# Will this change to a Trainium2 kernel pass its check?

The kernel runs 3 model parts in a row (pythia1b, helium, granmoe) on the 8 cores of one Trainium2 chip. It is written with Tile and Bass and kept as a source tree under src/, which a build step joins into one file. The check builds it, runs it in the instruction-level simulator with the race detector on, and compares the outputs with a reference. The source before the change passes.

## The change

~~~diff
--- a/src/granmoe/project.py
+++ b/src/granmoe/project.py
@@ -1,19 +1,23 @@
 from src.common.exchange import arrival
 from src.common.kit import ALU
 from src.common.norms import inverse_root
-from src.common.shapes import CORES, P
+from src.common.shapes import CORES, HALF, P
 from src.granmoe.config import PAIRS, PAST, SEQS, TILES, WIDTH
 def by_group(ap):
     return ap.rearrange("p g (r a) -> p r a g", a=2)
 def clear(k):
     k.pool.memset(k.a["g_x"], 0.0)
     k.cleared = k.settle("pool", k.pool.memset(k.a["g_mix"], 0.0))
+def keep_residual(k):
+    for j in range(2):
+        k.kept = k.done("pool", k.pool.tensor_copy(k.a["y_last"][:, j], k.a[f"recv_y{j}"][:, 0:4, HALF - SEQS :]))
 def inputs(k, bank):
     k.bank(bank)
+    k.hold(k.pe, k.kept)
     out = k.a.f32(bank, P, TILES * SEQS)
     for j in range(2):
         lane = out.rearrange("p (i j t) -> p j i t", i=4, j=2)[:, j]
-        k.pe.matmul(lane, k.a["ident"], k.a[f"recv_y{j}"][:, 0:4, 168:192], start=j == 0, stop=False, skip_group_check=True)
+        k.pe.matmul(lane, k.a["ident"], k.a["y_last"][:, j], start=j == 0, stop=False, skip_group_check=True)
     k.hold(k.pe, arrival(k, "x"))
     for r in range(CORES):
         last = k.pe.matmul(out, k.a["ident"], k.a["recv_x"][:, r, :], start=False, stop=r == CORES - 1, skip_group_check=True)
--- a/src/helium/plan.py
+++ b/src/helium/plan.py
@@ -17,7 +17,8 @@
     ("send_x", "const", 5632, (P, 192), BF16, "hdown", "decode"),
     ("recv_h0", "act", 27648, (P, 8, HALF), BF16, "hdown", "decode"),
     ("recv_h1", "act", 30720, (P, 8, HALF), BF16, "hdown", "decode"),
-    ("recv_x", "w1", 22528, (P, 8, 192), BF16, "hdown", "decode"),
+    ("recv_x", "act", 6144, (P, 8, 192), BF16, "hdown", "decode"),
+    ("y_last", "const", 6016, (P, 2, 4, 24), BF16, "gate_up", "decode"),
     ("own_h", "act", 14336, (P, 2, HALF), BF16, "decode", "decode"),
     ("piece_h", "w1", 25600, (96, 2, OWN), BF16, "decode", "decode"),
     ("rows_h0", "w1", 0, (96, 2048), BF16, "hdown", "final"),
--- a/src/pythia1b/plan.py
+++ b/src/pythia1b/plan.py
@@ -26,8 +26,8 @@
     ("send_b", "act", 21504, (P, TILES, HALF), BF16, "down_b", "down_a"),
     ("recv_b0", "act", 27648, (P, 8, HALF), BF16, "front", "down_a"),
     ("recv_b1", "act", 30720, (P, 8, HALF), BF16, "front", "down_a"),
-    ("recv_y0", "act", 6144, (P, 8, HALF), BF16, "down_b", "decode"),
-    ("recv_y1", "act", 9216, (P, 8, HALF), BF16, "down_b", "decode"),
+    ("recv_y0", "act", 6144, (P, 8, HALF), BF16, "down_b", "gate_up"),
+    ("recv_y1", "act", 9216, (P, 8, HALF), BF16, "down_b", "gate_up"),
     ("send_early", "w1", 56832, (P, TILES, EARLY), BF16, "down_b", "hdown"),
     ("recv_early", "act", 16896, (P, 8, 2 * EARLY), BF16, "down_b", "hdown"),
     ("send_late", "w1", 26624, (P, TILES, LATE), BF16, "hdown", "decode"),
--- a/src/schedule.py
+++ b/src/schedule.py
@@ -60,19 +60,20 @@
     k.stream.feed(rest, arrival(k, "y1"), sent(k, "y1"), k.keys_read)
     second.down_early(k, range(0, 16, 2))
     second.send_early(k)
+    project.keep_residual(k)
     prepare.load_library(k)
     h_body.squares(k, 0)
     h_body.squares(k, 1)
 def layer_two(k):
     h_body.inputs(k)
+    exchange.signal(k, "read", k.kept, *k.squared, k.h_in_ready[1, 7])
     h_body.gate_and_up(k)
     exchange.signal(k, "gated", k.gate_up_done)
     prepare.clear_parts(k)
     h_body.down_first(k)
-    gated = arrival(k, "gated")
+    exchange.gather(k, "x", k.a["send_x"], k.a["recv_x"], k.shared, arrival(k, "read"))
     jobs = [row_transfer(k.a["piece_b"][:, n, :], k.a["rows_b"][:, n]) for n in range(2)]
-    exchange.to_root(k, [exchange.Job("rows_b", jobs, (*k.pieces_b, gated))])
-    exchange.gather(k, "x", k.a["send_x"], k.a["recv_x"], k.shared, gated)
+    exchange.to_root(k, [exchange.Job("rows_b", jobs, (*k.pieces_b, arrival(k, "gated")))])
     h_body.early_rows(k)
     take(h_body.down_lane(k, 0))
     h_body.send_lane(k, 0)
~~~

## Review

The diff moves recv_x onto the bytes of recv_y0 and copies the last columns of recv_y0 and recv_y1 into y_last in keep_residual. This look at src/schedule.py, around the changed hunk, asks which calls stand before and after keep_residual, and which semaphore waits surround it.

~~~text
$ cat -n src/schedule.py | sed -n '30,109p'
30	    with k.open("final"):
31	        g_finish.fold(k, 1)
32	        exchange.all_sent(k)
33	    store.decoded(k)
34	def stored(k, rows, out):
35	    with k.open(rows) as section:
36	        store.rows_landed(k, section, rows)
37	    out(k)
38	def layer_one(k):
39	    for sp_half, act_half in zip(load.prompt(k, 0), load.prompt(k, 1)):
40	        k.stream.load(k.sp, *sp_half)
41	        k.stream.load(k.act, *act_half)
42	    vectors.load_gains(k)
43	    vectors.load_small(k)
44	    k.stream.feed(load.projections(k) + load.up(k) + load.out(k))
45	    vectors.load_own(k)
46	    k.stream.feed(g_load.projections(k) + g_load.past(k, "k_past", "k_past"))
47	    prompt.front(k)
48	    prompt.projections(k)
49	    k.stream.feed(h_load.gate(k) + h_load.up_low(k), k.k_filled)
50	    prompt.attention_and_up(k)
51	    k.hold(k.pool, k.softmax_done)
52	    project.clear(k)
53	    second.up_first_half(k)
54	    k.stream.feed(h_load.up_high(k), k.up_done)
55	    second.down_second_half(k)
56	    second.turn_keys(k)
57	    k.folded_b = [second.gather_half_b(k, lane) for lane in range(2)][-1]
58	    prepare.repeat_keys(k)
59	    rest = h_load.down(k) + g_load.past(k, "v_past", "v_stage") + g_load.output(k)
60	    k.stream.feed(rest, arrival(k, "y1"), sent(k, "y1"), k.keys_read)
61	    second.down_early(k, range(0, 16, 2))
62	    second.send_early(k)
63	    prepare.load_library(k)
64	    h_body.squares(k, 0)
65	    h_body.squares(k, 1)
66	def layer_two(k):
67	    h_body.inputs(k)
68	    h_body.gate_and_up(k)
69	    exchange.signal(k, "gated", k.gate_up_done)
70	    prepare.clear_parts(k)
71	    h_body.down_first(k)
72	    gated = arrival(k, "gated")
73	    jobs = [row_transfer(k.a["piece_b"][:, n, :], k.a["rows_b"][:, n]) for n in range(2)]
74	    exchange.to_root(k, [exchange.Job("rows_b", jobs, (*k.pieces_b, gated))])
75	    exchange.gather(k, "x", k.a["send_x"], k.a["recv_x"], k.shared, gated)
76	    h_body.early_rows(k)
77	    take(h_body.down_lane(k, 0))
78	    h_body.send_lane(k, 0)
79	    exchange.to_root(k, [exchange.Job("rows_early", [row_transfer(k.a["piece_early"], k.a["rows_early"])], (k.piece_early,))])
80	    prepare.sort_values(k)
81	def layer_three(k):
82	    lane_1 = h_body.down_lane(k, 1)
83	    take(lane_1, 2)
84	    g_body.decode(k, lane_1)
85	    second.send_late(k, k.late_parts, arrival(k, "gated"))
86	    g_body.late_rows(k)
87	    z = exchange.Job("z", [(lambda rank: k.a["recv_z"][:, rank, :], k.a["g_part"])], (k.part_z,), from_root=False)
88	    rows = [exchange.Job(f"rows_h{n}", [row_transfer(k.a["piece_h"][:, n, :], k.a[f"rows_h{n}"])], (k.pieces_h[n],), from_root=False) for n in range(2)]
89	    late = exchange.Job("rows_late", [row_transfer(k.a["piece_late"], k.a["rows_late"])], (*k.pieces_late,), from_root=False)
90	    exchange.to_root(k, [*rows, z, late])
~~~

The diff puts keep_residual after send_early and before load_library. In the lines listed, arrival y1 is named at line 60, for the feed stream; none of them names a hold of the pool on it. Following exchange.signal, gather and arrival from the diff, this look at src/common/exchange.py asks how signals are counted, who waits on them, and how the send of each name is ordered.

~~~text
$ cat -n src/common/exchange.py | sed -n '1,80p'
1	from typing import NamedTuple
2	from concourse.libnrt import PhysicalAddress
3	from concourse.replica_groups import get_dma_mask_from_physical, logical_to_physical_core_id
4	from src.common.order import Mark
5	from src.common.shapes import CORES, OWN
6	NODE_CORES, ALL_ENGINES = 128, 16
7	class Port:
8	    def __init__(self, k, name):
9	        self.arrived, self.sent = (k.tc.alloc_semaphore(f"{kind}_{name}") for kind in ("arrived", "sent"))
10	        self.total, self.own = 0, k.pool.remote_dma_broadcast_local_sem_inc
11	def _open(k, name, after):
12	    port = k.ports[name] = Port(k, name)
13	    k.hold(k.pool, *after)
14	    return port
15	def _send(k, name, out, in_, after, **pattern):
16	    port = _open(k, name, after)
17	    inst = k.pool.remote_dma_broadcast_einops(out, in_, port.arrived, port.sent, **pattern)
18	    port.total = inst.ins.remote_sem_inc()
19	class Job(NamedTuple):
20	    name: str
21	    transfers: list
22	    after: tuple
23	    from_root: bool = True
24	def to_root(k, jobs):
25	    ports = [Port(k, job.name) for job in jobs]
26	    for port, job in zip(ports, jobs):
27	        senders = range(0 if job.from_root else 1, CORES)
28	        port.total, port.own = sum(_engines(r) for r in senders) * len(job.transfers), ALL_ENGINES * len(job.transfers)
29	        k.ports[job.name] = port
30	    for arm in k.pool.switch_core_id(n=NODE_CORES):
31	        rank = arm.logical % CORES
32	        root = PhysicalAddress.from_phys(logical_to_physical_core_id(arm.logical - rank))
33	        mask = get_dma_mask_from_physical(arm.pa.phys, root.phys)
34	        assert mask.bit_count() == _engines(rank)
35	        for port, job in zip(ports, jobs):
36	            for mark in job.after:
37	                k.pool.wait_ge(mark.sem, mark.value)
38	            sent = 0
39	            if rank or job.from_root:
40	                for to, source in job.transfers:
41	                    k.pool.remote_dma(to(rank), source, port.arrived, port.sent, root.pnc, root.rid, mask)
42	                    sent += _engines(rank)
43	            if rank:
44	                k.pool.sem_inc(port.arrived, port.total)
45	            if sent < port.own:
46	                k.pool.sem_inc(port.sent, port.own - sent)
47	def all_sent(k):
48	    for name in k.ports:
49	        k.hold(k.pool, sent(k, name))
50	def _engines(rank):
51	    return ALL_ENGINES if rank < CORES // 2 else 8
52	def arrival(k, name):
53	    return Mark(k.ports[name].arrived, k.ports[name].total, None)
54	def sent(k, name):
55	    return Mark(k.ports[name].sent, k.ports[name].own, None)
56	def signal(k, name, *after):
57	    port = _open(k, name, after)
58	    inst = k.pool.remote_sem_update_broadcast(port.arrived, port.sent)
59	    port.total = inst.ins.remote_sem_inc()
60	def scatter(k, name, send, recv, *after):
61	    _send(k, name, recv, send, after, rearrange="R p S t -> S p R t")
62	def lane_of(ap, lane):
63	    return ap.rearrange("p (i j) t -> p j i t", j=2)[:, lane]
64	def both_lanes(ap):
65	    return ap.rearrange("p (i j) t -> p i (j t)", j=2)
66	def gather(k, name, mine, every, *after):
67	    _send(k, name, every, mine, after, repeat="R p f -> S p R f")
68	def row_transfer(piece, rows):
69	    return lambda rank: rows[:, rank * OWN : (rank + 1) * OWN], piece
~~~

exchange.py lines 52-59 showed signal holding the pool on its marks and then broadcasting, with arrival giving the count. Hazards to close: recv_x on recv_y0 bytes, readers of recv_y0 or recv_y1 after the read signal, keep_residual before y1 lands, y_last sharing const bytes, a pool order that blocks. Which lines name these tiles and marks anywhere in src?

~~~text
$ grep -rnE 'recv_y|recv_x|y_last|squared|h_in_ready|send_x|"y1"|"y0"|f"y\{|k\.shared|pieces_b|gate_up_done' src
src/schedule.py:21:        section.finish("w_gate h_up_lo h_up_hi", k.gate_up_done)
src/schedule.py:60:    k.stream.feed(rest, arrival(k, "y1"), sent(k, "y1"), k.keys_read)
src/schedule.py:69:    exchange.signal(k, "gated", k.gate_up_done)
src/schedule.py:74:    exchange.to_root(k, [exchange.Job("rows_b", jobs, (*k.pieces_b, gated))])
src/schedule.py:75:    exchange.gather(k, "x", k.a["send_x"], k.a["recv_x"], k.shared, gated)
src/common/kit.py:17:        self.loaded, self.ports, self.squared = {}, {}, ()
src/pythia1b/norm.py:21:    squared = squares_on_act(k, sums, x[:, 1, :], k.a["junk"])
src/pythia1b/norm.py:24:    k.hold(k.act, squared)
src/pythia1b/plan.py:29:    ("recv_y0", "act", 6144, (P, 8, HALF), BF16, "down_b", "decode"),
src/pythia1b/plan.py:30:    ("recv_y1", "act", 9216, (P, 8, HALF), BF16, "down_b", "decode"),
src/pythia1b/second.py:33:    exchange.gather(k, f"y{lane}", k.a["own_b"][:, lane, :], k.a[f"recv_y{lane}"], folded, arrival(k, f"part_b{lane}"))
src/pythia1b/second.py:39:    exchange.scatter(k, "part_early", both_lanes(k.a["send_early"]), k.a["recv_early"], k.now("act"), arrival(k, "y1"))
src/granmoe/body.py:14:    squared = project.inputs(k, 6)
src/granmoe/body.py:17:    project.root(k, 7, squared)
src/granmoe/project.py:16:        k.pe.matmul(lane, k.a["ident"], k.a[f"recv_y{j}"][:, 0:4, 168:192], start=j == 0, stop=False, skip_group_check=True)
src/granmoe/project.py:19:        last = k.pe.matmul(out, k.a["ident"], k.a["recv_x"][:, r, :], start=False, stop=r == CORES - 1, skip_group_check=True)
src/granmoe/project.py:26:def root(k, bank, squared):
src/granmoe/project.py:28:    k.hold(k.pe, squared)
src/granmoe/prepare.py:41:    k.hold(k.pool, k.gate_up_done)
src/granmoe/prepare.py:44:    k.hold(k.dve, k.loaded["v_stage"], k.gate_up_done)
src/helium/down.py:20:        k.shared = k.done(name, copy(k.a["send_x"][:, 24 * d : 24 * d + 24], out[:, FIRST:]))
src/helium/body.py:11:    k.h_in_ready = {}
src/helium/body.py:27:            k.pieces_b = to_rows(k, k.a["own_b"], halves, 7, ("dve", "dve"), k.folded_b)
src/helium/body.py:33:    k.gate_up_done = k.now("pe")
src/helium/norm.py:8:    k.hold(k.dve, arrival(k, f"y{lane}"))
src/helium/norm.py:10:        y, gain = k.a[f"recv_y{lane}"][:, i, :], k.a["gains"][:, GAIN_H + 2 * i + lane : GAIN_H + 2 * i + lane + 1]
src/helium/norm.py:11:        k.h_in_ready[lane, i] = k.done("dve", k.dve.tensor_scalar(k.a[f"h_in{lane}"][:, i, :], y, gain, None, ALU.mult))
src/helium/norm.py:13:    k.hold(k.act, arrival(k, f"y{lane}"), *free)
src/helium/norm.py:14:    k.squared += (k.done("act", k.act.activation(k.a["h_sq"][:, lane], k.a[f"recv_y{lane}"], ACT.Square)),)
src/helium/norm.py:17:    k.hold(k.dve, *k.squared)
src/helium/plan.py:17:    ("send_x", "const", 5632, (P, 192), BF16, "hdown", "decode"),
src/helium/plan.py:20:    ("recv_x", "w1", 22528, (P, 8, 192), BF16, "hdown", "decode"),
src/helium/gate_up.py:16:    k.hold(k.pe, k.h_in_ready[lane, i], loaded)
~~~

The grep showed recv_y0 and recv_y1 are read in helium/norm.py and project.py, and gathered at second.py:33; part_early is scattered at second.py:39 after arrival y1. It did not show a pool wait on y0. From these lines, this look at second.py asks how each y lane is sent, and which arrivals the pool has passed before keep_residual.

~~~text
$ cat -n src/pythia1b/second.py | sed -n '1,60p'
1	from src.common import exchange
2	from src.common.exchange import arrival, both_lanes, lane_of
3	from src.common.shapes import EARLY, HALF
4	from src.granmoe import prepare
5	from src.pythia1b import finish, mlp
6	RESIDUAL_BANK = 1
7	KEY_BANKS = (0, 2, 3, 4)
8	EARLY_TOKENS, LATE_TOKENS = slice(0, EARLY), slice(EARLY, HALF)
9	def up_first_half(k):
10	    for f, bank in enumerate((4, 5, 1, 6, 7, 0, 2, 3)):
11	        mlp.gelu(k, f, 0, bank, mlp.up(k, f, 0, bank))
12	    k.up_done = k.now("pe")
13	    for _ in prepare.fold_weights(k):
14	        pass
15	    k.weights_folded = k.now("dve")
16	def down_second_half(k):
17	    for lane in range(2):
18	        for i in range(8):
19	            d = 2 * i + lane
20	            mlp.down_tiles(k, [d], 1, slice(0, HALF), 4 + i % 4, k.a["send_b"][:, d : d + 1, :])
21	        exchange.scatter(k, f"part_b{lane}", lane_of(k.a["send_b"], lane), k.a[f"recv_b{lane}"], k.now("act"))
22	        if lane == 0:
23	            k.opened_b = finish.residual(k, "b", RESIDUAL_BANK)
24	def turn_keys(k):
25	    transposed = [prepare.transpose_keys(k, group, bank) for group, bank in enumerate(KEY_BANKS)]
26	    k.hold(k.dve, k.weights_folded)
27	    k.hold(k.act, k.weights_folded)
28	    for group, bank in enumerate(KEY_BANKS):
29	        prepare.keep_keys(k, group, bank, transposed[group], ("dve", "act")[group % 2])
30	    k.keys_made = (k.now("dve"), k.now("act"))
31	def gather_half_b(k, lane):
32	    folded = finish.fold_b(k, lane, RESIDUAL_BANK, k.opened_b)
33	    exchange.gather(k, f"y{lane}", k.a["own_b"][:, lane, :], k.a[f"recv_y{lane}"], folded, arrival(k, f"part_b{lane}"))
34	    return folded
35	def down_early(k, tiles):
36	    for d in tiles:
37	        mlp.down_tiles(k, [d, d + 1], 0, EARLY_TOKENS, (5, 6, 7, 4)[d // 2 % 4], k.a["send_early"][:, d : d + 2, :])
38	def send_early(k):
39	    exchange.scatter(k, "part_early", both_lanes(k.a["send_early"]), k.a["recv_early"], k.now("act"), arrival(k, "y1"))
40	def down_late(k, banks):
41	    for n, bank in enumerate(banks):
42	        d = 4 * n
43	        yield from mlp.down_steps(k, range(d, d + 4), 0, LATE_TOKENS, bank, k.a["send_late"][:, d : d + 4, :], step=2)
44	def send_late(k, *after):
45	    exchange.scatter(k, "part_late", both_lanes(k.a["send_late"]), k.a["recv_late"], *after)
46	    k.down_done = k.now("pe")
~~~

second.py line 33 gathers y0 and then y1, and line 39 holds the pool on arrival y1 before part_early; no pool wait on arrival y0 appears in these lines, so keep_residual's read of recv_y0 is an open hazard. From the diff's k.done and k.hold, this look at src/common/kit.py asks what each waits on and whether tiles get dependency tracking by themselves.

~~~text
$ cat -n src/common/kit.py | sed -n '1,80p'
1	from itertools import islice
2	from concourse import mybir
3	from src.common.order import ENGINES, Bank, Count, Section, hold
4	from src.common.stream import Stream
5	ALU = mybir.AluOpType
6	ACT = mybir.ActivationFunctionType
7	class Kit:
8	    def __init__(self, tc, arena, ins, outs):
9	        self.tc, self.nc, self.a, self.ins, self.outs = tc, tc.nc, arena, ins, outs
10	        self.pe, self.act, self.dve = tc.nc.tensor, tc.nc.scalar, tc.nc.vector
11	        self.pool, self.sp = tc.nc.gpsimd, tc.nc.sync
12	        self.counts = {name: Count(self, "count_" + name) for name in ENGINES}
13	        self.banks = [Bank(b) for b in range(8)]
14	        self.section, self.seen = None, {}
15	        self.stream = Stream(self)
16	        self.small = {name: Count(self, "small_" + name, step=16) for name in ("gains", "trig", "biases", "rest")}
17	        self.loaded, self.ports, self.squared = {}, {}, ()
18	    def all_counts(self):
19	        return [*self.counts.values(), *self.stream.slots, *self.small.values()]
20	    def open(self, name, ends=("pe", "act", "dve")):
21	        return Section(self, name, ends)
22	    def hold(self, engine, *marks):
23	        hold(self, engine, marks)
24	    def done(self, engine, inst):
25	        return self.counts[engine].mark(inst)
26	    def settle(self, engine, inst):
27	        mark = self.done(engine, inst)
28	        self.hold(getattr(self, engine), mark)
29	        return mark
30	    def now(self, engine):
31	        return self.counts[engine].now()
32	    def bank(self, number):
33	        self.hold(self.pe, *self.banks[number].free)
34	        self.banks[number].free = ()
35	    def release(self, number, *marks):
36	        self.banks[number].free += marks
37	def take(steps, n=99):
38	    for _ in islice(steps, n):
39	        pass
~~~

kit.py lines 22-29 showed that hold and done carry explicit marks, with no tracking seen there. From the y_last row at const 6016 and the recv_x row at act 6144, this look asks which other rows of const and act can share those bytes or live spans.

~~~text
$ grep -rnE '"const", (5[0-9]{3}|6[0-9]{3}|[0-4]?[0-9]{1,3}|7[0-9]{3}),|"act", ([0-9]{1,4}),|k\.open\(|section\.finish|SECTIONS|"const":' src
src/schedule.py:13:    with k.open("constants", ends=("pool",)):
src/schedule.py:16:    with k.open("stack") as section:
src/schedule.py:20:        section.finish("x w_v w_q w_k h_a h_m", k.up_done)
src/schedule.py:21:        section.finish("w_gate h_up_lo h_up_hi", k.gate_up_done)
src/schedule.py:23:        section.finish("rows_early", k.piece_early)
src/schedule.py:24:        section.finish("rows_h0 rows_h1", k.own_rows)
src/schedule.py:30:    with k.open("final"):
src/schedule.py:35:    with k.open(rows) as section:
src/common/arena.py:7:ZONES = {"const": (0, 6656), "w1": (6656, 61568), "w2": (68224, 32768), "w3": (100992, 40960), "act": (141952, 70400)}
src/common/consts.py:9:    ("ident", "const", 1856, (P, P), BF16, "front", "final"),
src/common/consts.py:10:    ("ones", "const", 2112, (P, P), BF16, "front", "final"),
src/common/consts.py:11:    ("causal", "const", 2368, (P, P), BF16, "front", "final"),
src/common/consts.py:12:    ("turn", "const", 2624, (64, 64), BF16, "front", "final"),
src/common/consts.py:13:    ("eps", "const", 2752, (P, 1), F32, "front", "final"),
src/common/consts.py:14:    ("eps_ln", "const", 2784, (P, 1), F32, "front", "final"),
src/common/store.py:7:    section.finish(rows, k.done("sp", k.sp.nop()))
src/pythia1b/plan.py:13:    ("hid_b", "act", 0, (P, 8, HALF), BF16, "attend", "down_b"),
src/pythia1b/plan.py:14:    ("hid_a", "act", 3072, (P, 8, HALF), BF16, "up", "decode"),
src/pythia1b/plan.py:15:    ("q_t", "act", 6144, (P, 2, T), BF16, "qk", "attend"),
src/pythia1b/plan.py:16:    ("k_t", "act", 7680, (P, 2, T), BF16, "qk", "attend"),
src/pythia1b/plan.py:17:    ("trig_raw", "act", 9216, (48, 2, 8, 32), BF16, "front", "front"),
src/pythia1b/plan.py:21:    ("probs_t", "act", 9216, (P, 3, T), BF16, "attend", "attend"),
src/pythia1b/plan.py:29:    ("recv_y0", "act", 6144, (P, 8, HALF), BF16, "down_b", "decode"),
src/pythia1b/plan.py:30:    ("recv_y1", "act", 9216, (P, 8, HALF), BF16, "down_b", "decode"),
src/pythia1b/plan.py:35:    ("own_b", "const", 4096, (P, 2, HALF), BF16, "down_b", "decode"),
src/pythia1b/plan.py:36:    ("own_early", "const", 4864, (P, 2, EARLY), BF16, "hdown", "decode"),
src/pythia1b/plan.py:44:    ("gains", "const", 0, (P, 88), F32, "front", "final"),
src/pythia1b/plan.py:45:    ("rows_ln", "const", 4096, (8, 1024), BF16, "front", "front"),
src/pythia1b/plan.py:46:    ("rows_rms", "const", 6144, (12, OWN), BF16, "front", "front"),
src/pythia1b/plan.py:47:    ("rows_qk", "const", 352, (2, OWN), BF16, "front", "front"),
src/pythia1b/plan.py:51:    ("bias", "const", 928, (P, 20), F32, "front", "final"),
src/pythia1b/plan.py:52:    ("stats", "const", 1024, (P, 2, 4, 6), F32, "front", "front"),
src/pythia1b/plan.py:53:    ("moments", "const", 1312, (P, 2, 2), F32, "front", "front"),
src/pythia1b/plan.py:54:    ("norm_scale", "const", 1344, (P, 3), F32, "front", "front"),
src/pythia1b/plan.py:55:    ("act_sums", "const", 1376, (P, 4), F32, "front", "front"),
src/pythia1b/plan.py:56:    ("row_max", "const", 1408, (P, 3, 2), F32, "front", "down_a"),
src/pythia1b/plan.py:57:    ("row_sum", "const", 1440, (P, 3, 2), F32, "front", "down_a"),
src/granmoe/plan.py:19:    ("g_trig", "const", 3264, (P, 2, 32), BF16, "front", "final"),
src/granmoe/plan.py:20:    ("row_trig", "const", 1472, (1, 2, 32), BF16, "front", "front"),
src/granmoe/plan.py:21:    ("parity", "const", 2816, (P, PAIRS, 2, 2), F32, "front", "final"),
(45 lines in all)
~~~

The grep put recv_y0 and recv_y1 at act 6144 and 9216, and rows_rms at const 6144 with span front to front; it cut 5 of 45 lines. From ZONES in arena.py:7 and the y_last row, this look over arena.py and order.py asks: what does a live span do, and is overlap refused?

~~~text
$ grep -rnE '^(class|def|PHASES|STAGES|ORDER|[A-Z_]+ =)|^    (def|for|assert|if|raise|with|return|self)|^        (self|assert|if|for|return|raise|k\.|tile|name|inst|yield|mark)|alloc|release|finish|front' src/common
src/common/warm.py:2:def warm(k, count, bank=0):
src/common/warm.py:4:    for _ in range(count):
src/common/warm.py:5:        k.pe.matmul(k.a.f32(bank, P, P), k.a["ident"], k.a["ones"], start=True, stop=True)
src/common/kit.py:5:ALU = mybir.AluOpType
src/common/kit.py:6:ACT = mybir.ActivationFunctionType
src/common/kit.py:7:class Kit:
src/common/kit.py:8:    def __init__(self, tc, arena, ins, outs):
src/common/kit.py:9:        self.tc, self.nc, self.a, self.ins, self.outs = tc, tc.nc, arena, ins, outs
src/common/kit.py:10:        self.pe, self.act, self.dve = tc.nc.tensor, tc.nc.scalar, tc.nc.vector
src/common/kit.py:11:        self.pool, self.sp = tc.nc.gpsimd, tc.nc.sync
src/common/kit.py:12:        self.counts = {name: Count(self, "count_" + name) for name in ENGINES}
src/common/kit.py:13:        self.banks = [Bank(b) for b in range(8)]
src/common/kit.py:14:        self.section, self.seen = None, {}
src/common/kit.py:15:        self.stream = Stream(self)
src/common/kit.py:16:        self.small = {name: Count(self, "small_" + name, step=16) for name in ("gains", "trig", "biases", "rest")}
src/common/kit.py:17:        self.loaded, self.ports, self.squared = {}, {}, ()
src/common/kit.py:18:    def all_counts(self):
src/common/kit.py:19:        return [*self.counts.values(), *self.stream.slots, *self.small.values()]
src/common/kit.py:20:    def open(self, name, ends=("pe", "act", "dve")):
src/common/kit.py:21:        return Section(self, name, ends)
src/common/kit.py:22:    def hold(self, engine, *marks):
src/common/kit.py:24:    def done(self, engine, inst):
src/common/kit.py:25:        return self.counts[engine].mark(inst)
src/common/kit.py:26:    def settle(self, engine, inst):
src/common/kit.py:27:        mark = self.done(engine, inst)
src/common/kit.py:28:        self.hold(getattr(self, engine), mark)
src/common/kit.py:29:        return mark
src/common/kit.py:30:    def now(self, engine):
src/common/kit.py:31:        return self.counts[engine].now()
src/common/kit.py:32:    def bank(self, number):
src/common/kit.py:33:        self.hold(self.pe, *self.banks[number].free)
src/common/kit.py:34:        self.banks[number].free = ()
src/common/kit.py:35:    def release(self, number, *marks):
src/common/kit.py:36:        self.banks[number].free += marks
src/common/kit.py:37:def take(steps, n=99):
src/common/kit.py:38:    for _ in islice(steps, n):
src/common/arena.py:5:WIDTH = {BF16: 2, F32: 4}
src/common/arena.py:6:PHASES = ("front", "qk", "attend", "up", "down_b", "down_a", "gate_up", "hdown", "decode", "final")
src/common/arena.py:7:ZONES = {"const": (0, 6656), "w1": (6656, 61568), "w2": (68224, 32768), "w3": (100992, 40960), "act": (141952, 70400)}
src/common/arena.py:8:TOTAL = 212736
(265 lines in all)
~~~

arena.py:6 gave the phase order with gate_up before hdown, but the output was cut before order.py, so overlap refusal stays open. second.py:33 sends y0 before y1, and second.py:39 holds the pool on an act mark and on arrival y1, not on arrival y0. Which pages say whether one remote DMA's arrival semaphore orders the data of an earlier remote DMA?

~~~text
$ grep -rnE '(remote|DMA|dma|descriptor|ring|queue).*(in order|FIFO|ordered|unordered|order between|overtake|happens.before|any order|out of order|race)' docs
(library or docs, not printed)
~~~

docs 05-dma-engines.md lines 425 and 520 said that, within one SDMA engine's queue, completion of a later descriptor shows the reads of an earlier one to be over but not its writes, and that a DMA reading another DMA's output should be issued after a wait for the first one's completion semaphore. Earlier grep lines gave arrival of y0 held in norm.py 8 and 13 alone, on dve and act. Does the library's detector also treat two remote transfers as unordered, or give queue order credit?

~~~text
$ grep -rnE '(race|Race|vector.clock|happens).*(dma|DMA|queue|remote|order)|(dma|DMA|remote|queue).*(race.detect|racy|happens|vector.clock)|def .*race' lib/concourse
(library or docs, not printed)
~~~

That search printed nothing on how the detector orders transfers, so this stays open. From h_body.squares and h_body.inputs in the diff's hunk, and pieces_b and h_in_ready in the grep lines of helium/body.py, this look asks where norm.py's y waits are issued relative to keep_residual, and whether down_first or pieces_b can block the moved gather.

~~~text
$ cat -n src/helium/body.py | sed -n '1,60p'
1	from src.common import exchange
2	from src.common.exchange import arrival, sent
3	from src.common.fold import to_rows
4	from src.common.shapes import EARLY
5	from src.helium import down, gate_up, norm
6	from src.pythia1b import finish
7	DOWN_BANKS = (0, 1, 2, 3)
8	def squares(k, lane):
9	    norm.squares(k, lane, sent(k, "part_b0"), sent(k, "part_b1"))
10	def inputs(k):
11	    k.h_in_ready = {}
12	    for lane in range(2):
13	        norm.scale_input(k, lane)
14	    norm.add_squares(k)
15	def gate_and_up(k):
16	    k.joined, k.gated = [None] * 7, [None] * 7
17	    k.act.preload_act_table_set("natural_log_exp_and_others")
18	    filled = gate_up.together(k, (0, 1, 2))
19	    norm.root(k, 1)
20	    k.act.preload_act_table_set("silu_and_others")
21	    gate_up.scale(k, 0, filled)
22	    gate_up.scale(k, 1, filled)
23	    for f in range(4):
24	        gate_up.join(k, f)
25	        if f == 0:
26	            halves = [(slice(96 * n, 96 * n + 96), k.a["piece_b"][:, n, :]) for n in range(2)]
27	            k.pieces_b = to_rows(k, k.a["own_b"], halves, 7, ("dve", "dve"), k.folded_b)
28	        gate_up.scale(k, f + 2, filled if f == 0 else gate_up.single(k, f + 2))
29	    gate_up.join(k, 4)
30	    gate_up.join(k, 5)
31	    gate_up.scale(k, 6, gate_up.single(k, 6))
32	    gate_up.join(k, 6)
33	    k.gate_up_done = k.now("pe")
34	def down_first(k):
35	    for d in range(3):
36	        down.product(k, d, DOWN_BANKS[d], range(6))
37	    opened = finish.residual(k, "early", 4)
38	    for d in range(8):
39	        bank = DOWN_BANKS[d % 4]
40	        down.keep_part(k, d, bank, down.product(k, d, bank, range(6, 7) if d < 3 else range(7)), "act")
41	    k.folded_early = finish.fold_early(k, 4, opened)
42	def down_lane(k, lane):
43	    for n, d in enumerate(range(8 + lane, 16, 2)):
44	        bank = DOWN_BANKS[n % 4]
45	        down.keep_part(k, d, bank, down.product(k, d, bank, range(7)), "dve" if n % 2 else "act")
46	        yield
47	def send_lane(k, lane):
48	    send = exchange.lane_of(k.a["send_h"], lane)
49	    exchange.scatter(k, f"part_h{lane}", send, k.a[f"recv_h{lane}"], k.now("act"), k.now("dve"), arrival(k, "gated"))
50	def early_rows(k):
51	    (k.piece_early,) = to_rows(k, k.a["own_early"], [(slice(0, EARLY), k.a["piece_early"])], 5, ("act",), k.folded_early)
~~~

body.py lines 8-14 put the norm.py y waits in squares and inputs, which schedule.py issues after keep_residual, so the y0 hazard has no close yet; down_first showed no wait on rows_b in body.py lines 34-41. The const rows cut earlier stay open: which helium and granmoe rows lie in const, and does one reach bytes 6016 to 6400?

~~~text
$ grep -rnE '"const", [23456][0-9]{3},.*"(down_b|gate_up|hdown|decode|final)"\)|EARLY =|EARLY, |HALF =|SEQS =|HALF, |overlap' src
src/common/consts.py:10:    ("ones", "const", 2112, (P, P), BF16, "front", "final"),
src/common/consts.py:11:    ("causal", "const", 2368, (P, P), BF16, "front", "final"),
src/common/consts.py:12:    ("turn", "const", 2624, (64, 64), BF16, "front", "final"),
src/common/consts.py:13:    ("eps", "const", 2752, (P, 1), F32, "front", "final"),
src/common/consts.py:14:    ("eps_ln", "const", 2784, (P, 1), F32, "front", "final"),
src/common/shapes.py:5:HALF = 192
src/common/shapes.py:6:EARLY, LATE = 128, 64
src/common/store.py:2:from src.common.shapes import EARLY, HALF
src/common/store.py:13:    _rows(k, k.outs[0][:EARLY, :], k.a["rows_early"])
src/common/store.py:15:    _rows(k, k.outs[0][EARLY:HALF, :], k.a["rows_late"])
src/pythia1b/mlp.py:2:from src.common.shapes import HALF, P, TILES, by_tile
src/pythia1b/mlp.py:7:    return slice(half * HALF, (half + 1) * HALF)
src/pythia1b/plan.py:2:from src.common.shapes import EARLY, HALF, LATE, OWN, P, T, TILES
src/pythia1b/plan.py:35:    ("own_b", "const", 4096, (P, 2, HALF), BF16, "down_b", "decode"),
src/pythia1b/plan.py:36:    ("own_early", "const", 4864, (P, 2, EARLY), BF16, "hdown", "decode"),
src/pythia1b/finish.py:4:from src.common.shapes import CORES, EARLY, HALF, LATE, P
src/pythia1b/finish.py:10:WIDTH = {"b": HALF, "early": EARLY}
src/pythia1b/second.py:3:from src.common.shapes import EARLY, HALF
src/pythia1b/second.py:8:EARLY_TOKENS, LATE_TOKENS = slice(0, EARLY), slice(EARLY, HALF)
src/granmoe/config.py:1:SEQS = 24
src/granmoe/plan.py:19:    ("g_trig", "const", 3264, (P, 2, 32), BF16, "front", "final"),
src/granmoe/plan.py:21:    ("parity", "const", 2816, (P, PAIRS, 2, 2), F32, "front", "final"),
src/granmoe/plan.py:22:    ("pick_new", "const", 3008, (NEW + 1, P), BF16, "front", "final"),
src/granmoe/plan.py:23:    ("g_x", "const", 3392, (P, TILES, PADDED), BF16, "up", "decode"),
src/granmoe/plan.py:34:    ("g_mix", "const", 3904, (P, 16, 2, 2), BF16, "up", "decode"),
src/helium/down.py:1:from src.common.shapes import HALF, P
src/helium/norm.py:4:from src.common.shapes import CORES, HALF, P
src/helium/plan.py:2:from src.common.shapes import HALF, OWN, P, TILES
src/helium/plan.py:17:    ("send_x", "const", 5632, (P, 192), BF16, "hdown", "decode"),
src/helium/finish.py:4:from src.common.shapes import HALF, P
~~~

No printed row reaches const 6016 to 6400 in later phases: own_early and send_x stop short, and rows_rms is a front row, so y_last looks clear. The grep had pointed to docs 05-dma-engines.md lines 423-425 and 520. Does the section from 423 name the rule on writes, the landing of one transfer before another, and what the detector reports?

~~~text
$ cat -n docs/trainium-docs/engines/05-dma-engines.md | sed -n '421,445p'
(library or docs, not printed)
~~~

The page's lines 425-427 say that, within one SDMA engine's queue, an earlier descriptor may still be writing when a later one completes, and that a dependent DMA is to be ordered by the first one's completion semaphore; they did not show what the detector reports. The y0 read in keep_residual therefore stays unguarded on every line read. What does the check on the changed kernel report?

## Verdict

1. The change copies recv_y0 and recv_y1 columns on the pool into y_last, puts recv_x on recv_y0's bytes (act 6144), and gathers x after a new "read" signal instead of "gated".
2. recv_x over recv_y0: the readers in the grep are norm.py:10 (dve), norm.py:14 (act) and project.py:16 (pe), and the diff replaces the last by the pool's copies. The signal holds the pool on k.kept, k.squared and h_in_ready[1, 7], and body.py:12 scales lane 0 before lane 1. The gather waits for that arrival, so this hazard looks closed, given in-order dve marks.
3. y_last spans const 6016 to 6400 (2*4*24*2 = 384 bytes). send_x ends at 5632 + 192*2 = 6016, and rows_rms is a front row. No clash was seen; arena checks were not read.
4. Pool order: the x gather now precedes rows_b. down_first (body.py:34-41) shows no wait on rows_b, so a deadlock is unlikely.
5. Risk that weighs most: the y0 read in keep_residual. Before, pe read it after h_in_ready, which followed dve's arrival of y0 (norm.py:8). Now the pool reads it after second.py:39, which holds an act mark and arrival y1, not arrival y0. The y0 arrival is held in norm.py:8 and 13, on dve and act, issued after keep_residual. y0 and y1 are separate transfers with separate semaphores (second.py:33). The detector's own rule was not seen; it likely reports a race on recv_y0.

Forecast: data race.

## The check

~~~text
tile_stack_pythia1b_helium_granmoe.py: 42 modules, 1615 lines
E   concourse.bass_interp.WorkerRaceCondition: Worker process crashed during simulation: 1 (exit code 1), 2 (exit code 1), 4 (exit code 1), 7 (exit code 1), 8 (exit code 1)
E   Worker 1 raised bass_rust.RaceCondition: Multi-core race on timed_kernel/recv_y0_1525: prior op issued by core 0, current op issued by core 0 (detected on core 0)
E   READ(timed_kernel/recv_y0_1525) without proper synchronization with prior op WRITE(timed_kernel/recv_y0_1525) that updates arrived_y0 to 2, but this READ only waited on arrived_y0 >= 0.
E   Prior Instruction I-1528 :  PL RemoteDMABroadcastHostgenTriggerAnt wait:S[arrived_part_b0]>=16 out=[dt.bfloat16@timed_kernel/recv_y0_1525_set:[[1536, 128], [1, 1536]]] in=[dt.bfloat16@timed_kernel/own_b_1523_set:[[384, 128], [1, 192]]] contiguous_bytes=384 remote_sem=122 remote_sem_name=arrived_y0 local_sem_update=SyncUpdate(sync_type='semaphore', id=123, ant_name='sent_y0', update_mode='sem-add-imm', update_value=16, update_reg=None) src_stride_d=0 src_stride_i=262144 src_stride_j=0 dst_stride_s=384 dst_stride_i=262144 dst_stride_j=0 dim_i=128 dim_j=1 dst_shared=False cce=0 cce_dtype=0 replica_group_size=8 port_peer_only=False  layer=timed_kernel
E   Current Instruction I-1762 :  PL TensorCopy out=[dt.bfloat16@timed_kernel/y_last_1761_set:[[192, 128], [1, 96]]] in=[dt.bfloat16@timed_kernel/recv_y0_1525_set+168:[[1536, 128], [192, 4], [1, 24]]]  update:S[count_pool]++1 layer=timed_kernel
E   Prior WRITE AP: PhysicalAccessPattern(ap=[[1536, 128], [1, 192]], offset=0, dtype=dt.bfloat16, dynamic_ap_info=None, memref='timed_kernel/recv_y0_1525', memsetref='timed_kernel/recv_y0_1525_set', shape_register=None, bass_ap=None)
E   Current READ AP: PhysicalAccessPattern(ap=[[1536, 128], [192, 4], [1, 24]], offset=168, dtype=dt.bfloat16, dynamic_ap_info=None, memref='timed_kernel/recv_y0_1525', memsetref='timed_kernel/recv_y0_1525_set', shape_register=None, bass_ap=None)
E   Shadow view of prior WRITE:1260
E   Shadow view of current READ:1331
E   Prior Instruction Traceback:
E     File "test_sim_stack_pythia1b_helium_granmoe.py", line 1161, in test_tile_stack_pythia1b_helium_granmoe
E       _rtest()
E     File "test_sim_stack_pythia1b_helium_granmoe.py", line 867, in test_tile_stack_pythia1b_helium_granmoe
E       _ret = tile_stack_pythia1b_helium_granmoe_kernel(tc, ins, outs)
E     File "src/main.py:23, in tile_stack_pythia1b_helium_granmoe_kernel
E       schedule__run(k)
E     File "src/schedule.py:17, in schedule__run
E       schedule__layer_one(k)
E     File "src/schedule.py:57, in schedule__layer_one
E       k.folded_b = [pythia1b_second__gather_half_b(k, lane) for lane in range(2)][-1]
E     File "src/pythia1b/second.py:33, in pythia1b_second__gather_half_b
E       common_exchange__gather(k, f"y{lane}", k.a["own_b"][:, lane, :], k.a[f"recv_y{lane}"], folded, common_exchange__arrival(k, f"part_b{lane}"))
E     File "src/common/exchange.py:67, in common_exchange__gather
E       common_exchange___send(k, name, every, mine, after, repeat="R p f -> S p R f")
E     File "src/common/exchange.py:17, in common_exchange___send
E       inst = k.pool.remote_dma_broadcast_einops(out, in_, port.arrived, port.sent, **pattern)
E     File "concourse/bass.py", line 830, in remote_dma_broadcast_einops
E   Current Instruction Traceback:
E     File "test_sim_stack_pythia1b_helium_granmoe.py", line 1161, in test_tile_stack_pythia1b_helium_granmoe
E       _rtest()
E     File "test_sim_stack_pythia1b_helium_granmoe.py", line 867, in test_tile_stack_pythia1b_helium_granmoe
E       _ret = tile_stack_pythia1b_helium_granmoe_kernel(tc, ins, outs)
E     File "src/main.py:23, in tile_stack_pythia1b_helium_granmoe_kernel
E       schedule__run(k)
E     File "src/schedule.py:17, in schedule__run
E       schedule__layer_one(k)
E     File "src/schedule.py:63, in schedule__layer_one
E       granmoe_project__keep_residual(k)
E     File "src/granmoe/project.py:13, in granmoe_project__keep_residual
E       k.kept = k.done("pool", k.pool.tensor_copy(k.a["y_last"][:, j], k.a[f"recv_y{j}"][:, 0:4, common_shapes__HALF - granmoe_config__SEQS :]))
E   caused by RuntimeError: in instruction I-1762: OpDebugInfo(OpDebugInfoData { op_name: None, tensorizer_id: None, filename: Some("tile_stack_pythia1b_helium_granmoe.py"), lineno: Some(660), bass_funcname: Some("granmoe_project__keep_residual"), kernel_name: Some("test_tile_stack_pythia1b_helium_granmoe:timed_kernel"), 
E   (The other workers' errors are in this exception's `raised`, and on stderr.)
1 failed
~~~

## Finding the cause

The run reported RaceCondition on recv_y0: the pool TensorCopy of keep_residual had waited arrived_y0 at 0 against the gather of second.py:33. The cure likely needs a pool wait on that arrival through k.hold. From kit.py line 3, which imports hold, this look at src/common/order.py asks how hold issues waits, and whether it skips marks already seen.

~~~text
$ cat -n src/common/order.py | sed -n '1,80p'
1	from typing import NamedTuple
2	ENGINES = ("pe", "act", "dve", "pool", "sp")
3	class Mark(NamedTuple):
4	    sem: object
5	    value: int
6	    section: str | None
7	class Count:
8	    def __init__(self, k, name, step=1):
9	        self.k, self.sem, self.step, self.value = k, k.tc.alloc_semaphore(name), step, 0
10	    def mark(self, inst):
11	        inst.then_inc(self.sem, self.step)
12	        self.value += self.step
13	        return self.now()
14	    def now(self):
15	        return Mark(self.sem, self.value, self.k.section.name)
16	class Bank:
17	    def __init__(self, number):
18	        self.number, self.free = number, ()
19	class Section:
20	    def __init__(self, k, name, ends):
21	        self.k, self.name, self.ends, self.finished = k, name, ends, {}
22	    def finish(self, names, *marks):
23	        for name in names.split():
24	            self.finished[name] = marks
25	    def __enter__(self):
26	        k = self.k
27	        assert k.section is None
28	        k.section, k.seen = self, {}
29	        for count in k.all_counts():
30	            count.value = 0
31	        for bank in k.banks:
32	            bank.free = ()
33	        k.a.touched.clear()
34	        k.loaded.clear()
35	        self.done = {}
36	        k.tc.no_sync_barrier()
37	        self.critical = k.tc.tile_critical(name=self.name, done=self.done)
38	        self.critical.__enter__()
39	        return self
40	    def __exit__(self, kind, value, trace):
41	        k = self.k
42	        if kind is None:
43	            self.list_done()
44	        k.section = None
45	        stop = self.critical.__exit__(kind, value, trace)
46	        if kind is None:
47	            k.tc.no_sync_barrier()
48	        return stop
49	    def list_done(self):
50	        k = self.k
51	        ends = [k.counts[name].now() for name in self.ends if k.counts[name].value]
52	        lists = {(m.sem, m.value): [] for marks in self.finished.values() for m in marks}
53	        free = {f"bank{b.number}": b.free for b in k.banks}
54	        for name in sorted(k.a.touched):
55	            marks = self.finished.get(name) or free.get(name) or ends
56	            for mark in marks:
57	                assert mark.section == self.name, f"{name}: finished at a mark of section {mark.section}"
58	                lists.setdefault((mark.sem, mark.value), []).append(k.a.whole(name))
59	        for c in k.all_counts():
60	            if c.value:
61	                lists.setdefault((c.sem, c.value), [])
62	        self.done.update(lists)
63	def hold(k, engine, marks):
64	    for mark in marks:
65	        if mark is None:
66	            continue
67	        assert mark.section in (None, k.section.name), f"a mark of section {mark.section} is waited for in {k.section.name}"
68	        key = (id(engine), id(mark.sem))
69	        if k.seen.get(key, 0) < mark.value:
70	            engine.wait_ge(mark.sem, mark.value)
71	            k.seen[key] = mark.value
~~~

order.py lines 63-71 showed hold issuing wait_ge for each mark larger than the one already seen per engine and semaphore, so arrival y0 would add one wait. From the reads of recv_y in the grep of helium/norm.py, which loop order and marks end in k.squared and h_in_ready[1, 7], the marks the read signal relies on?

~~~text
$ cat -n src/helium/norm.py | sed -n '1,40p'
1	from src.common.exchange import arrival
2	from src.common.kit import ACT, ALU
3	from src.common.norms import inverse_root
4	from src.common.shapes import CORES, HALF, P
5	from src.helium.config import WIDTH
6	from src.pythia1b.plan import GAIN_H
7	def scale_input(k, lane):
8	    k.hold(k.dve, arrival(k, f"y{lane}"))
9	    for i in range(CORES):
10	        y, gain = k.a[f"recv_y{lane}"][:, i, :], k.a["gains"][:, GAIN_H + 2 * i + lane : GAIN_H + 2 * i + lane + 1]
11	        k.h_in_ready[lane, i] = k.done("dve", k.dve.tensor_scalar(k.a[f"h_in{lane}"][:, i, :], y, gain, None, ALU.mult))
12	def squares(k, lane, *free):
13	    k.hold(k.act, arrival(k, f"y{lane}"), *free)
14	    k.squared += (k.done("act", k.act.activation(k.a["h_sq"][:, lane], k.a[f"recv_y{lane}"], ACT.Square)),)
15	def add_squares(k):
16	    sq = k.a["h_sq"]
17	    k.hold(k.dve, *k.squared)
18	    k.settle("dve", k.dve.tensor_tensor(sq[:, 0], sq[:, 0], sq[:, 1], ALU.add))
19	    k.settle("dve", k.dve.tensor_tensor(sq[:, 0, 0:4], sq[:, 0, 0:4], sq[:, 0, 4:8], ALU.add))
20	    k.square_sums = k.done("dve", k.dve.tensor_tensor(sq[:, 0, 0:2], sq[:, 0, 0:2], sq[:, 0, 2:4], ALU.add))
21	def root(k, bank):
22	    k.bank(bank)
23	    k.hold(k.pe, k.square_sums)
24	    out = k.a.f32(bank, P, HALF)
25	    for r in range(2):
26	        last = k.pe.matmul(out, k.a["ones"], k.a["h_sq"][:, 0, r, :], start=r == 0, stop=r == 1)
27	    k.hold(k.act, k.done("pe", last))
28	    k.root_ready = inverse_root(k, k.a["h_root"], out, WIDTH, k.a["eps"])
29	    k.release(bank, k.root_ready)
~~~

norm.py lines 8-14, with body.py lines 12-13, showed dve scaling lane 0 and lane 1 in order after each lane's own arrival, and act squaring under its own waits, so the read signal's marks cover those readers; the pool copy is the one that lacks its wait. Does a pool wait on the y0 arrival, put at the head of keep_residual, let the check pass?

The message names a data race on recv_y0: the write is the remote DMA of gather_half_b (second.py:33), which raises arrived_y0, and the read is the pool's TensorCopy in keep_residual (project.py:13), which had waited for arrived_y0 only at 0. Before the change pe read recv_y0 after k.h_in_ready, and dve marks that after norm.py:8 holds arrival y0. The new copy runs on the pool, issued after second.send_early, which holds an act mark and arrival y1, not arrival y0 (second.py:39). y0 and y1 are separate transfers with separate semaphores, so the arrival of y1 does not order the write of y0. The tensor_copy line added in keep_residual set the race off by moving the read to an engine without the y0 wait.

~~~diff
--- a/src/granmoe/project.py
+++ b/src/granmoe/project.py
@@ -9,6 +9,7 @@
     k.pool.memset(k.a["g_x"], 0.0)
     k.cleared = k.settle("pool", k.pool.memset(k.a["g_mix"], 0.0))
 def keep_residual(k):
+    k.hold(k.pool, arrival(k, "y0"))
     for j in range(2):
         k.kept = k.done("pool", k.pool.tensor_copy(k.a["y_last"][:, j], k.a[f"recv_y{j}"][:, 0:4, HALF - SEQS :]))
 def inputs(k, bank):
~~~

The pool now waits for the full arrival count of y0 before the first copy, and y1 is already held from send_early. The race on recv_y0 should be gone and the check will likely pass, since the read signal covers the copies, the squares and the scaled inputs before recv_x is written.

~~~text
tile_stack_pythia1b_helium_granmoe.py: 42 modules, 1616 lines
Relative error of output 0 in the simulator: 4.123e-03
Relative error of output 1 in the simulator: 4.884e-03
Relative error of output 2 in the simulator: 4.895e-03
1 passed
~~~

## Why

The change adds keep_residual in src/granmoe/project.py, where the pool copies columns of recv_y0 and recv_y1 into y_last. Before that copy the pool had waited for arrival y1, in send_early (src/pythia1b/second.py:39), but not for arrival y0. The two lanes are separate gathers (second.py:33) with separate arrival semaphores. The check raised RaceCondition on recv_y0: the write raises arrived_y0, while the pool's TensorCopy had waited for it only at 0. With one added hold of the pool on arrival y0 at the head of keep_residual, and the rest of the change kept, the check passed.

In these runs, reads of recv_y0 passed where the reading engine had waited for arrived_y0 itself or for a mark of an engine that had, and the pool's copy failed where it had waited for y1's arrival but not y0's.

Read before the verdict: src/schedule.py:30-109, src/common/exchange.py:1-80, src/pythia1b/second.py:1-60, src/common/kit.py:1-80, src/helium/body.py:1-60, docs/trainium-docs/engines/05-dma-engines.md:421-445.
